# Will this change to a Trainium2 kernel pass its check?

The kernel runs 3 model parts in a row (qwen306, citri, f5) on the 8 cores of one Trainium2 chip. It is written with Tile and Bass and kept as a source tree under src/, which a build step joins into one file. The check builds it, runs it in the instruction-level simulator with the race detector on, and compares the outputs with a reference. The source before the change passes.

## The change

~~~diff
--- a/src/common/attend.py
+++ b/src/common/attend.py
@@ -44,8 +44,9 @@
             self.back[t].append(mover(nc.vector.tensor_copy(dst, src) if on_dve else nc.scalar.copy(dst, src)))
     def values(self, t):
         s, acc = self.s, self.k.arena.bank(6)[:, 0:256]
-        s.pe.need(*self.back[t], self.out.get(t - 1))
+        s.pe.need(self.out.get(t - 1))
         for kt in range(self.keys[t]):
+            s.pe.need(self.back[t][kt // 4])
             m = self.k.nc.tensor.matmul(acc, self.v[:, kt, :], self.probT[:, t % 2, 256 * kt : 256 * kt + 256], start=kt == 0, stop=kt == self.keys[t] - 1)
         self.mixed[t] = s.pe(m)
         warm(self.k, s, self.idle, 7)
--- a/src/common/kit.py
+++ b/src/common/kit.py
@@ -8,7 +8,7 @@
         self.tc, self.nc, self.ins, self.outs = tc, tc.nc, ins, outs
         self.alu = mybir.AluOpType
         self.sems = {n: tc.alloc_semaphore(f"lane_{n}") for n in LANES}
-        self.loads = [tc.alloc_semaphore(f"load{i}") for i in range(15)]
+        self.loads = [tc.alloc_semaphore(f"load{i}") for i in range(12)]
         self.arena = Arena(self.nc, stack)
         self.consts = Consts(self)
         self.stream = Stream(self)
--- a/src/f5/setup.py
+++ b/src/f5/setup.py
@@ -4,7 +4,7 @@
 ALU, ACT = mybir.AluOpType, mybir.ActivationFunctionType
 def load(k, s):
     for j, n in enumerate(("f5_cos", "f5_sin")):
-        m = s.dma(k.loads[14], k.f["cnat"][:, j], k.ins[n].rearrange("(i p) f -> p i f", p=128))
+        m = s.dma(k.loads[2], k.f["cnat"][:, j], k.ins[n].rearrange("(i p) f -> p i f", p=128))
     s.ends_at(m, k.f["cnat"])
 def tables(k, s):
     nc, f, c, ar = k.nc, k.f, k.consts, k.arena
--- a/src/qwen306/attention.py
+++ b/src/qwen306/attention.py
@@ -2,15 +2,15 @@
 from src.common.order import Section
 from src.qwen306.config import A_TILES, B_TILES
 from src.qwen306.qkv import STEPS, Qkv
-ORDER = (0, 1, 2, 3, 4, 5, 7, 6)
+ORDER = (0, 1, 2, 3, 7, 6, 5, 4)
 EARLY = 4
 BESIDE = {9: 2, 10: 3, 11: 3}
 def place_of(q, i):
     if i in A_TILES:
         j = 2 * (i - 3)
-        return q["mixS"][:, 0, j : j + 2, :, :], 2
+        return q["mixS"][:, j : j + 2, 0], 2
     j = 16 * B_TILES.index(i)
-    return q["mixS"][:, 1, :, :, j : j + 16], 8
+    return q["mixS"][:, :, 1, :, j : j + 16], 8
 def attention(k):
     nc, q, c, ar = k.nc, k.q, k.consts, k.arena
     with Section(k, "qwen_attention") as s:
--- a/src/qwen306/oproj.py
+++ b/src/qwen306/oproj.py
@@ -22,7 +22,7 @@
     x2, sq = [], []
     for m8 in range(KT):
         acc = cols(ar.bank(m8 // 4), m8 % 4).rearrange("p (h n) -> p h n", h=2)
-        pairs = [(cols(blocks(need[kk // 4][0].t, 4)[:, kk % 4, :], m8), q["mixA"][:, :, kk // 2, kk % 2, :]) for kk in range(OT)]
+        pairs = [(cols(blocks(need[kk // 4][0].t, 4)[:, kk % 4, :], m8), q["mixA"][:, kk // 2, :, kk % 2, :]) for kk in range(OT)]
         m = chain(s, acc, pairs, [need[kk // 4][1] for kk in range(OT)])
         if m8 in (3, 5, 7):
             heads, lo = s.pe(m), (0, 4, 6)[len(x2)]
--- a/src/qwen306/plan.py
+++ b/src/qwen306/plan.py
@@ -23,8 +23,8 @@
     "V": (51712, [P, 8, 128], BF16),
     "prob": (0, [P, 2, 2, 1024], BF16),
     "probT": (8192, [P, 2, 2048], BF16),
-    "mixS": (53760, [P, 2, 8, 2, 64], BF16),
-    "mixA": (57856, [P, 2, 8, 2, 64], BF16),
+    "mixS": (53760, [P, 8, 2, 2, 64], BF16),
+    "mixA": (57856, [P, 8, 2, 2, 64], BF16),
     "xo": (61952, [P, 1024], BF16),
     "xoT": (64000, [P, 8, 128], BF16),
     "x2T": (0, [P, 8, 128], F32),
--- a/src/qwen306/start.py
+++ b/src/qwen306/start.py
@@ -43,8 +43,8 @@
     ins, c = k.ins, k.consts
     with Section(k, "vectors") as s:
         vec = lambda b, names: {f"{n}{b}": ins[f"citri_{n}{b}"] for n in names}
-        c.load_rows(s, k.loads[12], {n: v for b in (0, 1) for n, v in vec(b, ("taps", "g_a", "b_a", "b_down", "b_ex", "ls")).items()}, 1)
+        c.load_rows(s, k.loads[0], {n: v for b in (0, 1) for n, v in vec(b, ("taps", "g_a", "b_a", "b_down", "b_ex", "ls")).items()}, 1)
         f5 = {f"f5_{n}": ins[f"f5_{n}"] for n in ("cond", "b_mod", "b_q", "b_k", "b_v", "b_o", "b_up", "b_down")}
         f5_load(k, s)
-        c.load_rows(s, k.loads[13], {**vec(0, ("b_up", "b_sq")), **vec(1, ("b_up", "b_sq")), **f5}, 2)
+        c.load_rows(s, k.loads[1], {**vec(0, ("b_up", "b_sq")), **vec(1, ("b_up", "b_sq")), **f5}, 2)
 
--- a/src/schedule.py
+++ b/src/schedule.py
@@ -34,10 +34,9 @@
     own_x(k)
     k.stream.fill("down2")
     vectors(k)
-    halves = [tuple(q[n][:, h].rearrange("p r h t -> p r (h t)") for n in ("mixA", "mixS")) for h in range(2)]
     with exchange(k, q["mixA"][:]) as x:
         attention(k)
-        x.all_to_all(halves, "R p S f -> S p R f")
+        x.all_to_all([tuple(q[n][:].rearrange("p r a h t -> p r (a h t)") for n in ("mixA", "mixS"))], "R p S f -> S p R f")
     turn_vectors(k)
     qmlp.own_pass(k)
     qmlp.partner_pass(k)
~~~

## Review

The change touches attention output layout, semaphore reuse in loads, the ORDER of attention tiles and the waits in values. What does src/common/attend.py wait on before each matmul and copy?

~~~text
$ cat -n src/common/attend.py | sed -n '1,75p'
1	from src.common.softmax import RowStats, exp_rows, normalize
2	from src.common.warm import warm
3	class Attention:
4	    def __init__(self, k, s, keys, tensors, stats, scores, collect, room=None, ahead=lambda u: True, dve_brings=lambda t: False, idle=0):
5	        self.k, self.s, self.keys = k, s, keys
6	        self.prob, self.probT, self.v, self.stat = (tensors[n] for n in ("prob", "probT", "V", "stat"))
7	        self.emit, self.collect, self.room, self.ahead, self.dve_brings, self.idle = scores, collect, room or self.pairs, ahead, dve_brings, idle
8	        self.rows = RowStats(self.stat[:, stats:], 2 * len(keys))
9	        self.score, self.exp, self.norm, self.turned, self.back, self.mixed, self.out, self.acc, self.chunks = ({} for _ in range(9))
10	    def p(self, u):
11	        return self.prob[:, u // 2 % 2, u % 2, 0 : 128 * self.keys[u // 2]]
12	    def pairs(self, u):
13	        return self.k.arena.psum[u % 2], (self.exp.get(u - 2),)
14	    def scores(self, u):
15	        self.acc[u], ready = self.room(u)
16	        self.s.pe.need(*ready)
17	        self.score[u] = self.s.pe(self.emit(u, self.acc[u]))
18	    def softmax(self, u):
19	        acc = self.acc[u][:, 0 : 128 * self.keys[u // 2]]
20	        self.exp[u] = exp_rows(self.k, self.s, self.rows, u, acc, self.p(u), self.score[u], self.turned.get(u // 2 - 2))
21	    def normalize(self, t):
22	        self.norm[t] = normalize(self.k, self.s, self.rows, 2 * t, [self.p(2 * t), self.p(2 * t + 1)], [self.exp[2 * t], self.exp[2 * t + 1]])
23	    def turn(self, t):
24	        s, chunks = self.s, []
25	        s.pe.need(self.norm[t])
26	        for b in range(0, self.keys[t], 4):
27	            bank = self.k.arena.bank16(4 + b // 4)
28	            s.pe.need(*(self.back[o][b // 4] for o in (t - 1, t - 2) if o in self.back and len(self.back[o]) > b // 4))
29	            for kt in range(b, min(b + 4, self.keys[t])):
30	                for h in range(2):
31	                    at = 256 * (kt - b) + 128 * h
32	                    m = self.k.nc.tensor.transpose(bank[:, at : at + 128], self.prob[:, t % 2, h, 128 * kt : 128 * kt + 128], self.k.consts.ident[:])
33	            chunks.append(s.pe(m))
34	        warm(self.k, s, self.idle, 7)
35	        self.turned[t], self.chunks[t] = chunks[-1], chunks
36	    def bring(self, t):
37	        nc, s, self.back[t] = self.k.nc, self.s, []
38	        for b in range(0, self.keys[t], 4):
39	            on_dve = b == 0 and (self.dve_brings(t) or t > len(self.keys) - 3)
40	            mover = s.dve if on_dve else s.act
41	            mover.need(self.chunks[t][b // 4], self.mixed.get(t - 2))
42	            end = min(b + 4, self.keys[t])
43	            dst, src = self.probT[:, t % 2, 256 * b : 256 * end], self.k.arena.bank16(4 + b // 4)[:, 0 : 256 * (end - b)]
44	            self.back[t].append(mover(nc.vector.tensor_copy(dst, src) if on_dve else nc.scalar.copy(dst, src)))
45	    def values(self, t):
46	        s, acc = self.s, self.k.arena.bank(6)[:, 0:256]
47	        s.pe.need(*self.back[t], self.out.get(t - 1))
48	        for kt in range(self.keys[t]):
49	            m = self.k.nc.tensor.matmul(acc, self.v[:, kt, :], self.probT[:, t % 2, 256 * kt : 256 * kt + 256], start=kt == 0, stop=kt == self.keys[t] - 1)
50	        self.mixed[t] = s.pe(m)
51	        warm(self.k, s, self.idle, 7)
52	        s.act.need(self.mixed[t])
53	        self.out[t] = self.collect(t, acc)
54	    def behind(self, t, h):
55	        if t > 0:
56	            self.turn(t - 1) if h else self.normalize(t - 1)
57	        if t > 1:
58	            self.values(t - 2) if h else self.bring(t - 2)
59	    def run(self):
60	        n = len(self.keys)
61	        for u in range(2 * n):
62	            for v in (u, u + 1):
63	                if v < 2 * n and v not in self.score and (v == u or self.ahead(v)):
64	                    self.scores(v)
65	            self.softmax(u)
66	            self.behind(u // 2, u % 2)
67	            yield u
68	        self.normalize(n - 1)
69	        self.bring(n - 2)
70	        self.turn(n - 1)
71	        self.bring(n - 1)
72	        self.values(n - 2)
73	        self.values(n - 1)
74	        ar, last = self.k.arena, n - 1
75	        self.s.ends_at(self.turned[last], self.prob, self.k.consts.ident)
~~~

Each values matmul kt now waits on back[t][kt // 4], whose index matches the bring chunk of four key tiles. How does src/qwen306/attention.py use the order, place_of and the V tiles, and which keys go to which tile?

~~~text
$ cat -n src/qwen306/attention.py | sed -n '1,80p'
1	from src.common.attend import Attention
2	from src.common.order import Section
3	from src.qwen306.config import A_TILES, B_TILES
4	from src.qwen306.qkv import STEPS, Qkv
5	ORDER = (0, 1, 2, 3, 4, 5, 7, 6)
6	EARLY = 4
7	BESIDE = {9: 2, 10: 3, 11: 3}
8	def place_of(q, i):
9	    if i in A_TILES:
10	        j = 2 * (i - 3)
11	        return q["mixS"][:, 0, j : j + 2, :, :], 2
12	    j = 16 * B_TILES.index(i)
13	    return q["mixS"][:, 1, :, :, j : j + 16], 8
14	def attention(k):
15	    nc, q, c, ar = k.nc, k.q, k.consts, k.arena
16	    with Section(k, "qwen_attention") as s:
17	        x = Qkv(k, s)
18	        def scores(u, acc):
19	            i, h = ORDER[u // 2], u % 2
20	            n = 128 * (i + 1)
21	            for c0 in range(0, n, 512):
22	                c1 = min(c0 + 512, n)
23	                nc.tensor.matmul(acc[:, c0:c1], q["qkT"][:, h, 128 * i : 128 * i + 128], q["qkT"][:, 2, c0:c1], start=True, stop=c1 < n)
24	            return nc.tensor.matmul(acc[:, n - 128 : n], c.ident[:], c.mask[:], start=False, stop=True)
25	        def collect(t, acc):
26	            dst, ns = place_of(q, ORDER[t])
27	            return s.act(nc.scalar.copy(dst, acc.rearrange("p (h s t) -> p s h t", h=2, s=ns)))
28	        def room(u):
29	            keys = x.ev_r[ORDER[u // 2]]
30	            if u < 2 * EARLY:
31	                return ar.bank(7 * (u % 2)), (keys, a.exp.get(u - 2), x.ev_t[7])
32	            return ar.psum[u % 2], (keys, a.exp.get(u - 2), a.exp.get(u - 3), x.ev_r[7], x.ev_q[7], x.ev_q[6])
33	        a = Attention(k, s, [i + 1 for i in ORDER], q, 64, scores, collect, room, lambda u: u < 2 * EARLY or 7 in x.ev_r)
34	        units = a.run()
35	        for t in range(STEPS):
36	            for _ in range(BESIDE.get(t, 0)):
37	                next(units)
38	            x.step(t)
39	        for _ in units:
40	            pass
41	        x.close()
42	        s.ends_at(a.score[15], q["qkT"], c.mask)
43	        s.ends_at(a.out[7], q["mixS"])
~~~

place_of gives the same s, h, t shape under both layouts, while tile 7 moves from step 6 to step 4 and no wait on V appears in values. When and on which engine does src/qwen306/qkv.py write V, and what are ev_r and ev_q?

~~~text
$ cat -n src/qwen306/qkv.py | sed -n '80,150p'
80	        self.pe_q[i] = s.pe(m)
81	        s.act.need(self.pe_q[i], self.sums.get(i - 2))
82	        for h in range(3):
83	            sums = s.act(nc.scalar.activation(q["junk"][:, i % 2, 128 * h : 128 * h + 128], acc[:, 128 * h : 128 * h + 128], ACT.Square, accum_out=r[:, h : h + 1]))
84	        self.sums[i] = sums
85	        s.pool.need(sums, self.ee.get(i))
86	        m = s.pool(nc.gpsimd.tensor_scalar(out=r, in0=r, scalar1=1.0 / HEAD, scalar2=self.eex[:, i : i + 1], op0=ALU.mult, op1=ALU.add))
87	        s.pool.need(m)
88	        s.pool.need(s.pool(nc.gpsimd.tensor_tensor(out=r, in0=r, in1=self.k.consts.minus_half[:].to_broadcast([128, 3]), op=ALU.pow)))
89	        self.head_r[i] = s.pool(nc.gpsimd.tensor_scalar(out=r[:, 2:3], in0=r[:, 2:3], scalar1=SCALE, scalar2=None, op0=ALU.mult))
90	    def normed(self, i):
91	        nc, q, s = self.k.nc, self.k.q, self.s
92	        acc = self.k.arena.bank(PROJECT[i % 3])
93	        s.act.need(self.head_r[i], self.roped.get(i - 2))
94	        for h in range(3):
95	            cut = slice(128 * h, 128 * h + 128)
96	            self.qk[i] = s.act(nc.scalar.activation(q["qk"][:, i % 2, cut], acc[:, cut], ACT.Identity, scale=self.ssh[:, i, h : h + 1]))
97	        s.act.need(self.rstd[i])
98	        self.ev_q[i] = s.act(nc.scalar.activation(q["V"][:, i, :], acc[:, 384:512], ACT.Identity, scale=self.rx[:, i : i + 1]))
99	    def rotate(self, i):
100	        nc, q, s = self.k.nc, self.k.q, self.s
101	        s.dve.need(self.tables, self.qk[i])
102	        qk, t1, t2, rop = (q[n][:, i % 2, :] for n in ("qk", "t1", "t2", "rop"))
103	        a, b = q["ropeA"][:, i], q["ropeB"][:, i]
104	        for h0, h1, kind in ((0, 2, 0), (2, 3, 1)):
105	            cut = lambda ap, c0, c1: ap.rearrange("p (h e) -> p h e", e=128)[:, h0:h1, c0:c1]
106	            wide = lambda ap, c0, c1: ap[:, kind : kind + 1, c0:c1].to_broadcast([128, h1 - h0, c1 - c0])
107	            nc.vector.tensor_tensor(out=cut(t1, 0, 128), in0=cut(qk, 0, 128), in1=wide(a, 0, 128), op=ALU.mult)
108	            nc.vector.tensor_tensor(out=cut(t2, 0, 64), in0=cut(qk, 64, 128), in1=wide(b, 0, 64), op=ALU.mult)
109	            m = s.dve(nc.vector.tensor_tensor(out=cut(t2, 64, 128), in0=cut(qk, 0, 64), in1=wide(b, 64, 128), op=ALU.mult))
110	        s.dve.need(m, self.pe_r.get(i - 2))
111	        self.roped[i] = s.dve(nc.vector.tensor_tensor(out=rop, in0=t1, in1=t2, op=ALU.add))
112	    def turn_heads(self, i):
113	        nc, q, s = self.k.nc, self.k.q, self.s
114	        bank = self.k.arena.bank16(TURN_HEADS)[:, 0:384]
115	        s.pe.need(self.roped[i], self.ev_r.get(i - 1))
116	        self.pe_r[i] = s.pe(turn_blocks(s, bank, [cols(q["rop"][:, i % 2, :], h) for h in range(3)]))
117	        mover, dst, src = s.act if i > 5 else s.dve, q["qkT"][:, :, 128 * i : 128 * i + 128], bank.rearrange("p (h n) -> p h n", h=3)
118	        mover.need(self.pe_r[i])
119	        self.ev_r[i] = mover(nc.scalar.copy(dst, src) if i > 5 else nc.vector.tensor_copy(dst, src))
120	    def close(self):
121	        q, s = self.k.q, self.s
122	        for name, _, _ in QKV:
123	            self.k.stream.free(s, f"w{name}", self.pe_q[7])
124	        for i in range(TILES):
125	            s.ends_at(self.roped[i], q[f"xin{i}"])
126	        s.ends_at(self.pe_q[7], q["xT"])
127	        s.ends_at(self.roped[7], *(q[n] for n in ("qk", "ropeA", "ropeB", "t1", "t2", "junk", "junkx0", "junkx1")), self.k.consts.minus_half)
128	        s.ends_at(self.pe_r[7], q["rop"])
~~~

The hazards to weigh are a count on loads[0] to [2] that other increments reach, V read before its write, banks 0 to 7 shared, and an exchange layout mismatch. How does start.py use the loads and when?

~~~text
$ cat -n src/qwen306/start.py | sed -n '1,60p'
1	from concourse import mybir
2	from src.common.order import Section
3	from src.f5.setup import load as f5_load, tables as f5_tables
4	ALU = mybir.AluOpType
5	def start(k):
6	    nc, ins, q, c = k.nc, k.ins, k.q, k.consts
7	    x = ins["qwen306_x"]
8	    load_x = lambda s, i: s.dma(k.loads[i], q[f"xin{i}"][:], x[128 * i : 128 * (i + 1), :])
9	    with Section(k, "qwen_start") as s:
10	        ident = c.build(s)
11	        rows = c.load_rows(s, k.loads[8], {n: ins[f"qwen306_{n}"] for n in ("g_qn", "g_kn", "g_m")}, 0, nc.scalar)
12	        ga = s.dma(k.loads[9], q["ga16"][:], ins["qwen306_g_a"].rearrange("(p k) -> p k", k=8), nc.scalar)
13	        xin = [load_x(s, 0)]
14	        k.stream.pump(s, "wq")
15	        k.stream.pump(s, "wv", nc.scalar)
16	        xin += [load_x(s, i) for i in range(1, 4)]
17	        nc.scalar.preload_act_table_set("natural_log_exp_and_others")
18	        load = lambda sem, out, src: s.dma(k.loads[sem], out, src.rearrange("(i p) f -> p i f", p=128))
19	        cs, sn = load(10, q["cos"][:], ins["qwen306_cos"]), load(11, q["sin"][:], ins["qwen306_sin"])
20	        xin += [load_x(s, i) for i in range(4, 8)]
21	        for i in range(8):
22	            s.ends_at(xin[i], q[f"xin{i}"])
23	        cols = c.turn_rows(s, 0, 6, (ident, rows))
24	        gain = k.arena.bank(7)[:, 0:256]
25	        for j, n in enumerate(("g_qn", "g_kn")):
26	            m = nc.tensor.matmul(gain[:, 128 * j : 128 * j + 128], *reversed(c.bias_row(n, 0, 128)), start=True, stop=True)
27	        s.act.need(s.pe(m))
28	        g = s.act(nc.scalar.copy(q["gain"][:], gain))
29	        s.ends_at(g, q["gain"])
30	        s.ends_at(cs, q["cos"])
31	        s.ends_at(sn, q["sin"])
32	        s.dve.need(ga)
33	        m = s.dve(nc.vector.tensor_copy(q["ga"][:], q["ga16"][:]))
34	        s.ends_at(m, q["ga"], q["ga16"])
35	        s.ends_at(g, k.arena.psum[3])
36	    k.stream.fill("wo3")
37	def turn_vectors(k):
38	    with Section(k, "turn_vectors") as s:
39	        for page in (1, 2):
40	            k.consts.turn_rows(s, page, 5 + page - 1, ())
41	        f5_tables(k, s)
42	def vectors(k):
43	    ins, c = k.ins, k.consts
44	    with Section(k, "vectors") as s:
45	        vec = lambda b, names: {f"{n}{b}": ins[f"citri_{n}{b}"] for n in names}
46	        c.load_rows(s, k.loads[12], {n: v for b in (0, 1) for n, v in vec(b, ("taps", "g_a", "b_a", "b_down", "b_ex", "ls")).items()}, 1)
47	        f5 = {f"f5_{n}": ins[f"f5_{n}"] for n in ("cond", "b_mod", "b_q", "b_k", "b_v", "b_o", "b_up", "b_down")}
48	        f5_load(k, s)
49	        c.load_rows(s, k.loads[13], {**vec(0, ("b_up", "b_sq")), **vec(1, ("b_up", "b_sq")), **f5}, 2)
~~~

ev_q in normed writes V on the activation engine, and loads[0] to [7] carry xin0 to xin7. How do dma and need in src/common/order.py turn a semaphore into an awaited count?

~~~text
$ cat -n src/common/order.py | sed -n '1,70p'
1	from typing import NamedTuple
2	class Mark(NamedTuple):
3	    lane: object
4	    n: int
5	class Lane:
6	    def __init__(self, engine, sem):
7	        self.engine, self.sem, self.n, self.seen = engine, sem, 0, {}
8	    def __call__(self, inst):
9	        inst.then_inc(self.sem, 1)
10	        self.n += 1
11	        return Mark(self, self.n)
12	    def need(self, *marks):
13	        for m in marks:
14	            if m is not None and self.seen.get(m.lane, 0) < m.n:
15	                self.engine.wait_ge(m.lane.sem, m.n)
16	                self.seen[m.lane] = m.n
17	class Section:
18	    def __init__(self, kit, name):
19	        self.kit, self.name, nc = kit, name, kit.nc
20	        self.pe = Lane(nc.tensor, kit.sems["pe"])
21	        self.act = Lane(nc.scalar, kit.sems["act"])
22	        self.dve = Lane(nc.vector, kit.sems["dve"])
23	        self.pool = Lane(nc.gpsimd, kit.sems["pool"])
24	        self.sp = Lane(nc.sync, kit.sems["sp"])
25	        self.dmas, self.ends, self.done = {}, {}, {}
26	    def __enter__(self):
27	        self.guard = self.kit.tc.tile_critical(name=self.name, done=self.done)
28	        self.guard.__enter__()
29	        return self
30	    def dma(self, sem, out, in_, engine=None):
31	        lane = self.dmas.setdefault(id(sem), Lane(None, sem))
32	        (engine or self.kit.nc.sync).dma_start(out=out, in_=in_).then_inc(sem, 16)
33	        lane.n += 16
34	        return Mark(lane, lane.n)
35	    def ends_at(self, mark, *tensors):
36	        for t in tensors:
37	            self.ends[id(t)] = (t, mark)
38	    def __exit__(self, *exc):
39	        if exc[0] is None:
40	            for t, mark in self.ends.values():
41	                self.done.setdefault((mark.lane.sem, mark.n), []).append(t[:])
42	            for lane in (self.pe, self.act, self.dve, self.pool, self.sp, *self.dmas.values()):
43	                if lane.n:
44	                    self.done.setdefault((lane.sem, lane.n), [])
45	        return self.guard.__exit__(*exc)
~~~

The receiving side in src/qwen306/oproj.py takes the new index order of mixA. Which layout, index order and events does oproj.py use to read mixA?

~~~text
$ cat -n src/qwen306/oproj.py | sed -n '1,60p'
1	from concourse import bass, mybir
2	from src.common.mm import blocks, chain, cols, turn_blocks
3	from src.common.norm import mean_over_width
4	from src.qwen306.config import KT, OT
5	ALU, ACT = mybir.AluOpType, mybir.ActivationFunctionType
6	def own_x(k):
7	    nc, x, xo = k.nc, k.ins["qwen306_x"], k.q["xo"]
8	    pid = nc.sync.partition_id()
9	    nc.sync.dma_start(out=xo[0:64, :], in_=x[bass.ds(pid * 64 + 384, 64), :])
10	    for j, tile in enumerate((7, 0, 1, 2)):
11	        nc.sync.dma_start(out=xo[64 + 16 * j : 80 + 16 * j, :], in_=x[bass.ds(pid * 16 + 128 * tile, 16), :])
12	def turn_own_x(k, s):
13	    nc, q, ar = k.nc, k.q, k.arena
14	    turned = s.pe(turn_blocks(s, ar.bank16(4), [cols(q["xo"], kk) for kk in range(KT)]))
15	    s.act.need(turned)
16	    s.ends_at(turned, q["xo"], k.consts.ident)
17	    return s.act(nc.scalar.copy(q["xoT"][:].rearrange("p k n -> p (k n)"), ar.bank16(4)))
18	def oproj(k, s):
19	    nc, q, c, ar = k.nc, k.q, k.consts, k.arena
20	    xo = turn_own_x(k, s)
21	    need = [k.stream.use(s, f"wo{j}") for j in range(4)]
22	    x2, sq = [], []
23	    for m8 in range(KT):
24	        acc = cols(ar.bank(m8 // 4), m8 % 4).rearrange("p (h n) -> p h n", h=2)
25	        pairs = [(cols(blocks(need[kk // 4][0].t, 4)[:, kk % 4, :], m8), q["mixA"][:, :, kk // 2, kk % 2, :]) for kk in range(OT)]
26	        m = chain(s, acc, pairs, [need[kk // 4][1] for kk in range(OT)])
27	        if m8 in (3, 5, 7):
28	            heads, lo = s.pe(m), (0, 4, 6)[len(x2)]
29	            if not x2:
30	                s.sp.need(heads)
31	            s.dve.need(heads, xo)
32	            part = lambda name: q[name][:, lo : m8 + 1, :].rearrange("p k n -> p (k n)")
33	            x2.append(s.dve(nc.vector.tensor_tensor(out=part("x2T"), in0=ar.bank(m8 // 4)[:, 128 * (lo % 4) : 128 * (m8 % 4) + 128], in1=part("xoT"), op=ALU.add)))
34	            s.act.need(x2[-1])
35	            sq.append(s.act(nc.scalar.activation(part("sqT"), part("x2T"), ACT.Square)))
36	            s.pe.need(x2[-1])
37	    acc = ar.bank(4)[:, 0:128]
38	    s.pe.need(xo)
39	    mean = mean_over_width(k, s, acc, [q["sqT"][:, i, :] for i in range(KT)], [sq[0], sq[0], sq[1], sq[2]])
40	    s.act.need(mean)
41	    r = s.act(nc.scalar.activation(q["rb"][:], acc, ACT.Ln, bias=c.eps6[:]))
42	    s.act.need(r)
43	    r = s.act(nc.scalar.activation(q["rb"][:], q["rb"][:], ACT.Exp, scale=-0.5))
44	    s.dve.need(r, x2[-1])
45	    h = [s.dve(nc.vector.scalar_tensor_tensor(out=q["h2T"][:, i, :], in0=q["x2T"][:, i, :], scalar=c.col("g_m", i), in1=q["rb"][:], op0=ALU.mult, op1=ALU.mult)) for i in range(KT)]
46	    for j in range(4):
47	        k.stream.free(s, f"wo{j}", heads)
48	    s.ends_at(heads, q["mixA"])
49	    s.ends_at(x2[-1], q["xoT"])
50	    s.ends_at(mean, q["sqT"], c.ones)
51	    s.ends_at(r, c.eps6)
52	    s.ends_at(h[-1], q["x2T"], q["h2T"], q["rb"], c.cols[0])
53	    return h
~~~

In what order does src/schedule.py run start, own_x, vectors, attention and turn_vectors?

~~~text
$ cat -n src/schedule.py | sed -n '1,80p'
1	from src.citri import output as citri_output
2	from src.citri import halo
3	from src.citri import plan as cplan
4	from src.citri.gate import gate
5	from src.citri.mix import mix
6	from src.common.arena import KEEP
7	from src.common.exchange import exchange
8	from src.f5 import attention as f5_attention
9	from src.f5 import mlp as f5_mlp
10	from src.f5 import output as f5_output
11	from src.f5 import plan as fplan
12	from src.qwen306 import mlp as qmlp
13	from src.qwen306 import output as qwen_output
14	from src.qwen306 import plan as qplan
15	from src.qwen306.attention import attention
16	from src.qwen306.oproj import own_x
17	from src.qwen306.start import start, turn_vectors, vectors
18	def plans(k):
19	    plan = k.arena.plan
20	    k.q = plan(qplan.TABLE, "q") | plan(qplan.IN_RING, "q", 0)
21	    k.t = plan(cplan.TABLE, "c") | plan(cplan.IN_RING, "c", 0)
22	    k.f = plan(fplan.TABLE, "f") | plan(fplan.KEPT, "f", KEEP)
23	    k.stream.plan(qplan.loads(k.ins))
24	    k.stream.plan(cplan.loads(k.ins), cplan.ELSEWHERE)
25	    k.stream.plan(fplan.loads(k.ins))
26	def run(k):
27	    plans(k)
28	    qwen(k)
29	    citri(k)
30	    f5(k)
31	def qwen(k):
32	    q = k.q
33	    start(k)
34	    own_x(k)
35	    k.stream.fill("down2")
36	    vectors(k)
37	    halves = [tuple(q[n][:, h].rearrange("p r h t -> p r (h t)") for n in ("mixA", "mixS")) for h in range(2)]
38	    with exchange(k, q["mixA"][:]) as x:
39	        attention(k)
40	        x.all_to_all(halves, "R p S f -> S p R f")
41	    turn_vectors(k)
42	    qmlp.own_pass(k)
43	    qmlp.partner_pass(k)
44	    with exchange(k, k.t["eA"][:]) as x:
45	        qmlp.finish(k)
46	        halo.edges(k)
47	        halo.gather(k, x)
48	def citri(k):
49	    mix(k, 0, "fup1")
50	    gate(k, 0, "fdown0")
51	    mix(k, 1, None)
52	    gate(k, 1, "fdown3")
53	def f5(k):
54	    f = k.f
55	    with exchange(k, f["hA"][:]) as x:
56	        f5_attention.enter(k)
57	        x.all_gather((f["hA"][:].rearrange("p r k t -> p r (k t)"), f["hS"][:].rearrange("p k t -> p (k t)"), "R p f -> S p R f"), hold=True)
58	    citri_output.turn_out(k)
59	    with exchange(k, f["mA"][:]) as x:
60	        f5_attention.attention(k)
61	        x.all_to_all([(f["mA"][:], f["mS"][:])], "R p S t -> S p R t")
62	    halves = [(f[f"y2all{i}"][:], f[f"y2n{i}"][:]) for i in range(2)]
63	    with exchange(k, *(out for out, _ in halves), stream="out", sems=2) as x:
64	        f5_mlp.mlp(k)
65	        qwen_output.store(k)
66	        citri_output.store(k)
67	        x.to_zero(*halves)
68	    f5_output.store(k)
~~~

Marks in order.py start at zero in each Section, so a second section on loads[0] depends on what tile_critical does with done. Which lines of the docs describe it, or describe semaphores reused between critical sections?

~~~text
$ grep -rnE 'tile_critical|done=|semaphore rac|sem_clear|reuse.*semaphore|semaphore.*reuse' docs
(library or docs, not printed)
~~~

For done=, docs/trainium-docs/programming-models/02-tile.md line 147 lets sections share a semaphore, since the values are counted from where each section begins. What must hold before a later section may increment a shared semaphore again?

~~~text
$ cat -n docs/trainium-docs/programming-models/02-tile.md | sed -n '116,178p'
(library or docs, not printed)
~~~

By 02-tile.md line 157, an increment of a semaphore listed in done= is held back until the earlier section has reached its count; line 174 excepts increments from other cores. Attention.values also serves another user; schedule.py named src/f5/attention.py. What orders the V writes and bank 6 ahead of values in that file?

~~~text
$ cat -n src/f5/attention.py | sed -n '1,80p'
1	from concourse import mybir
2	from src.common.attend import Attention
3	from src.common.mm import blocks, chain, cols, turn_blocks
4	from src.common.order import Section
5	from src.common.warm import warm
6	from src.f5.config import KT, QT, SCALE, SHIFT_A, WARM, source
7	from src.f5.norm import modulated
8	from src.f5.setup import derived
9	ALU, ACT = mybir.AluOpType, mybir.ActivationFunctionType
10	def enter(k):
11	    nc, f = k.nc, k.f
12	    with Section(k, "f5_norm") as s:
13	        d = derived(k, s)
14	        s.dve.need(d)
15	        x = k.t["y1T"][:, :, 0:64]
16	        modulated(k, s, x, x, 6, None, f["hS"], 0, SHIFT_A, 2)
17	        marks = [s.dve(nc.vector.tensor_scalar(out=f["xb"][:, i, :], in0=k.t["y1T"][:, source(i), 0:64], scalar1=f["mb"][:, i : i + 1], scalar2=None, op0=ALU.add)) for i in range(KT)]
18	        nc.scalar.preload_act_table(ACT.Exp)
19	        s.ends_at(marks[0], f["hS"])
20	        s.ends_at(marks[-1], f["xb"], k.t["y1T"], f["mb"], f["nrm"], f["mod"], f["mod1"])
21	def qkv(k, s):
22	    nc, f, c, ar = k.nc, k.f, k.consts, k.arena
23	    item, loaded = k.stream.use(s, "fqkv")
24	    warm(k, s, WARM["gather"], 7)
25	    s.pe.need(loaded)
26	    biased, out = [], []
27	    def project(j, bias, scale):
28	        m = s.pe(chain(s, ar.bank(j), [(cols(blocks(item.t, KT)[:, kk, :], j), f["hA"][:, :, kk, :]) for kk in range(KT)]))
29	        s.act.need(m)
30	        biased.append(s.act(nc.scalar.activation(f["qb"][:, j, :], ar.bank(j), ACT.Identity, bias=bias, scale=scale)))
31	        return m
32	    def rope(j):
33	        s.pe.need(biased[j])
34	        m = s.pe(nc.tensor.matmul(ar.bank(3 + j), f["turn"][:], f["qb"][:, j, :], start=True, stop=True))
35	        s.dve.need(biased[j])
36	        a = s.dve(nc.vector.tensor_tensor(out=f["t1"][:, j, :], in0=f["qb"][:, j, :], in1=f["cosT"][:], op=ALU.mult))
37	        s.dve.need(m)
38	        b = s.dve(nc.vector.tensor_tensor(out=f["t2"][:, j, :], in0=ar.bank(3 + j), in1=f["sinT"][:], op=ALU.mult))
39	        s.dve.need(a, b)
40	        out.append(s.dve(nc.vector.tensor_tensor(out=f["qkT"][:, j, :], in0=f["t1"][:, j, :], in1=f["t2"][:, j, :], op=ALU.add)))
41	    project(0, c.span("f5_b_q"), 1.0)
42	    project(1, f["bk8"][:], SCALE)
43	    rope(0)
44	    last = project(2, c.span("f5_b_v"), 1.0)
45	    rope(1)
46	    s.pe.need(biased[2])
47	    turned = s.pe(turn_blocks(s, ar.bank16(5), [cols(f["qb"][:, 2, :], i) for i in range(QT)]))
48	    s.act.need(turned)
49	    v = s.act(nc.scalar.copy(f["V"][:].rearrange("p i n -> p (i n)"), ar.bank16(5)[:, 0:512]))
50	    k.stream.free(s, "fqkv", last)
51	    s.ends_at(last, f["hA"])
52	    s.ends_at(v, f["qb"])
53	    s.ends_at(out[1], f["t1"], f["t2"], f["turn"], f["cosT"], f["sinT"], f["bk8"], c.cols[2])
54	    return out[1], v
55	def attention(k):
56	    nc, f = k.nc, k.f
57	    with Section(k, "f5_attention") as s:
58	        ready = qkv(k, s)
59	        def scores(u, acc):
60	            i, h = u // 2, 64 * (u % 2)
61	            s.pe.need(*ready)
62	            return nc.tensor.matmul(acc[:, 0:512], f["qkT"][h : h + 64, 0, 128 * i : 128 * i + 128], f["qkT"][h : h + 64, 1, :], start=True, stop=True)
63	        def collect(t, acc):
64	            for h in (0, 64):
65	                dst = f["mS"][h : h + 64, 2 * t : 2 * t + 2, :].rearrange("p s t -> p (s t)")
66	                m = s.act(nc.scalar.copy(dst, acc[h : h + 64, 2 * h : 2 * h + 128]))
67	            return m
68	        a = Attention(k, s, [QT] * QT, f, 0, scores, collect, dve_brings=lambda t: t % 2 == 0, idle=WARM["step"])
69	        for _ in a.run():
70	            pass
71	        s.ends_at(a.score[7], f["qkT"])
72	        s.ends_at(a.out[3], f["mS"])
~~~

f5 runs QT key tiles per step and its scores wait on the V copy. Which marks end PSUM, V and probT in the tail of run in attend.py?

~~~text
$ cat -n src/common/attend.py | sed -n '74,90p'
74	        ar, last = self.k.arena, n - 1
75	        self.s.ends_at(self.turned[last], self.prob, self.k.consts.ident)
76	        self.s.ends_at(self.mixed[last], self.probT, self.v)
77	        self.s.ends_at(self.norm[last], self.stat)
78	        self.s.ends_at(self.exp[2 * n - 1], ar.psum[0], ar.psum[1])
79	        self.s.ends_at(self.mixed[last], ar.psum[2])
80	        self.s.ends_at(self.out[last], ar.psum[3])
~~~

Encoding of one pair with a run of 256 elements stays open.

## Verdict

1. The change reuses loads[0] to [2], runs tiles 7, 6, 5, 4 last, waits per chunk in values, and sends mixS as one pair.
2. Semaphores: start.py line 8 puts xin0 to xin2 on loads[0] to [2]; vectors increments them again. order.py lines 40 to 44 list their final counts in done. For a semaphore listed there, 02-tile.md line 157 offsets the waits of a body by what was counted before it and holds its increments back until the earlier section has reached its count; increments from other cores are excepted (line 174). So vectors' increments cannot satisfy the xin waits early. xin loads precede vectors on nc.sync, so no cycle follows.
3. V and early tile 7: step 4 scores wait for ev_r[7], ev_q[7] and ev_q[6] (attention.py line 32), before values(4). Line 33 keeps the scores of u=8 from being emitted ahead, at u=7, while ev_r[7] does not exist. In f5, scores wait for V (lines 54, 61).
4. Chunks: back[t][kt // 4] covers the four key tiles that bring copied. The last matmul has waited for each chunk, so mixed[t] still guards probT and psum[2]. Bank 6 keeps its out[t-1] wait; banks 4 and 5 keep line 28.
5. Layout: place_of keeps shapes [8 or 2, 2, 16 or 64]; mixA becomes [source, half, head, token], and oproj indexes kk // 2, :, kk % 2, giving the former operand. Sizes stay 4096 bytes at 53760 and 57856.
6. Open: encoding of the 256-element run was not read; it is likely accepted, since f5 sends one pair likewise. The semaphore reuse weighs most and is closed. It passes.

Forecast: passes.

## The check

~~~text
tile_stack_qwen306_citri_f5.py: 34 modules, 1581 lines
Relative error of output 0 in the simulator: 2.907e-03
Relative error of output 1 in the simulator: 3.428e-03
Relative error of output 2 in the simulator: 4.257e-03
1 passed
~~~

## What the pass rests on

The check passed and answered the question of encoding as well. turn (attend.py line 28) and out[t - 1] already cover most back marks before values, except the DVE chunk of the last step. Does warm in src/common/warm.py wait on anything that covers it?

~~~text
$ cat -n src/common/warm.py | sed -n '1,20p'
1	def warm(k, s, n, bank):
2	    if n:
3	        cols = k.arena.warm[:]
4	        for _ in range(n):
5	            m = k.nc.tensor.matmul(k.arena.bank(bank), cols[:, 0:128], cols, start=True, stop=True)
6	        s.ends_at(s.pe(m), k.arena.warm, k.arena.psum[bank // 2])
~~~

Which lines does values in src/common/attend.py hold after the change?

~~~text
$ cat -n src/common/attend.py | sed -n '36,76p'
36	    def bring(self, t):
37	        nc, s, self.back[t] = self.k.nc, self.s, []
38	        for b in range(0, self.keys[t], 4):
39	            on_dve = b == 0 and (self.dve_brings(t) or t > len(self.keys) - 3)
40	            mover = s.dve if on_dve else s.act
41	            mover.need(self.chunks[t][b // 4], self.mixed.get(t - 2))
42	            end = min(b + 4, self.keys[t])
43	            dst, src = self.probT[:, t % 2, 256 * b : 256 * end], self.k.arena.bank16(4 + b // 4)[:, 0 : 256 * (end - b)]
44	            self.back[t].append(mover(nc.vector.tensor_copy(dst, src) if on_dve else nc.scalar.copy(dst, src)))
45	    def values(self, t):
46	        s, acc = self.s, self.k.arena.bank(6)[:, 0:256]
47	        s.pe.need(self.out.get(t - 1))
48	        for kt in range(self.keys[t]):
49	            s.pe.need(self.back[t][kt // 4])
50	            m = self.k.nc.tensor.matmul(acc, self.v[:, kt, :], self.probT[:, t % 2, 256 * kt : 256 * kt + 256], start=kt == 0, stop=kt == self.keys[t] - 1)
51	        self.mixed[t] = s.pe(m)
52	        warm(self.k, s, self.idle, 7)
53	        s.act.need(self.mixed[t])
54	        self.out[t] = self.collect(t, acc)
55	    def behind(self, t, h):
56	        if t > 0:
57	            self.turn(t - 1) if h else self.normalize(t - 1)
58	        if t > 1:
59	            self.values(t - 2) if h else self.bring(t - 2)
60	    def run(self):
61	        n = len(self.keys)
62	        for u in range(2 * n):
63	            for v in (u, u + 1):
64	                if v < 2 * n and v not in self.score and (v == u or self.ahead(v)):
65	                    self.scores(v)
66	            self.softmax(u)
67	            self.behind(u // 2, u % 2)
68	            yield u
69	        self.normalize(n - 1)
70	        self.bring(n - 2)
71	        self.turn(n - 1)
72	        self.bring(n - 1)
73	        self.values(n - 2)
74	        self.values(n - 1)
75	        ar, last = self.k.arena, n - 1
76	        self.s.ends_at(self.turned[last], self.prob, self.k.consts.ident)
~~~

warm adds no wait, and line 49 is the wait in values on the back copies. turn(t + 1) waits on them at line 28 before values(t), except in the last step, whose DVE chunk has no other wait on PE. Does the race detector report it without line 49?

Line 49 of src/common/attend.py orders the matmuls of values on PE after the copies that fill probT. For earlier steps turn already waited on these marks at line 28, and in the last step out[t - 1] on ACT also covers the ACT copy of chunk 1. Chunk 0 of the last step is copied by nc.vector.tensor_copy (lines 39 and 44), and nothing else makes PE wait for that DVE mark. Without line 49 the first four key tiles of tile 4 would read probT unordered with the write.

~~~diff
--- a/src/common/attend.py
+++ b/src/common/attend.py
@@ -46,7 +46,6 @@
         s, acc = self.s, self.k.arena.bank(6)[:, 0:256]
         s.pe.need(self.out.get(t - 1))
         for kt in range(self.keys[t]):
-            s.pe.need(self.back[t][kt // 4])
             m = self.k.nc.tensor.matmul(acc, self.v[:, kt, :], self.probT[:, t % 2, 256 * kt : 256 * kt + 256], start=kt == 0, stop=kt == self.keys[t] - 1)
         self.mixed[t] = s.pe(m)
         warm(self.k, s, self.idle, 7)
~~~

A data race is likely: the detector's RaceCondition should name probT of the qwen attention, between the DVE tensor_copy at line 44 and a PE matmul in values of attend.py, likely on all workers.

~~~text
tile_stack_qwen306_citri_f5.py: 34 modules, 1580 lines
E   concourse.bass_interp.WorkerRaceCondition: Worker process crashed during simulation: 1 (exit code 1), 2 (exit code 1), 3 (exit code 1), 4 (exit code 1), 5 (exit code 1), 6 (exit code 1), 7 (exit code 1), 8 (exit code 1)
E   Worker 1 raised bass_rust.RaceCondition: Single-core race (core 0)
E   READ(timed_kernel/q_probT_138) without proper synchronization with prior op WRITE(timed_kernel/q_probT_138) which is DVE instruction #151, but this READ is only synchronized with DVE instructions through #150.
E   Prior Instruction I-1358 : DVE TensorCopy wait:S[lane_pe]>=59 out=[dt.bfloat16@timed_kernel/q_probT_138_set+2048:[[4096, 128], [1, 1024]]] in=[dt.bfloat16@pair2_set:[[2048, 128], [1, 1024]]]  update:S[lane_dve]++1 layer=timed_kernel
E   Current Instruction I-1370 :  PE Matmult wait:S[lane_act]>=104 out=[dt.float32@pair3_set:[[1024, 128], [1, 256]]] in=[dt.bfloat16@timed_kernel/q_probT_138_set+2048:[[4096, 128], [1, 256]], dt.bfloat16@timed_kernel/q_V_136_set:[[1024, 128], [1, 128]]] start_tensor_calc=True stop_tensor_calc=False tile_size=(128, 128) tile_position=(0, 0)  layer=timed_kernel
E   Prior WRITE AP: PhysicalAccessPattern(ap=[[4096, 128], [1, 1024]], offset=2048, dtype=dt.bfloat16, dynamic_ap_info=None, memref='timed_kernel/q_probT_138', memsetref='timed_kernel/q_probT_138_set', shape_register=None, bass_ap=None)
E   Current READ AP: PhysicalAccessPattern(ap=[[4096, 128], [1, 256]], offset=2048, dtype=dt.bfloat16, dynamic_ap_info=None, memref='timed_kernel/q_probT_138', memsetref='timed_kernel/q_probT_138_set', shape_register=None, bass_ap=None)
E   Shadow view of prior WRITE:58
E   Shadow view of current READ:494
E   Prior Instruction Traceback:
E     File "test_sim_stack_qwen306_citri_f5.py", line 1161, in test_tile_stack_qwen306_citri_f5
E       _rtest()
E     File "test_sim_stack_qwen306_citri_f5.py", line 867, in test_tile_stack_qwen306_citri_f5
E       _ret = tile_stack_qwen306_citri_f5_kernel(tc, ins, outs)
E     File "src/main.py:12, in tile_stack_qwen306_citri_f5_kernel
E       schedule__run(common_kit__Kit(tc, ins, outs, stack))
E     File "src/schedule.py:28, in schedule__run
E       schedule__qwen(k)
E     File "src/schedule.py:38, in schedule__qwen
E       qwen306_attention__attention(k)
E     File "src/qwen306/attention.py:39, in qwen306_attention__attention
E       for _ in units:
E     File "src/common/attend.py:71, in run
E       self.bring(n - 1)
E     File "src/common/attend.py:44, in bring
E       self.back[t].append(mover(nc.vector.tensor_copy(dst, src) if on_dve else nc.scalar.copy(dst, src)))
E   Current Instruction Traceback:
E     File "test_sim_stack_qwen306_citri_f5.py", line 1161, in test_tile_stack_qwen306_citri_f5
E       _rtest()
E     File "test_sim_stack_qwen306_citri_f5.py", line 867, in test_tile_stack_qwen306_citri_f5
E       _ret = tile_stack_qwen306_citri_f5_kernel(tc, ins, outs)
E     File "src/main.py:12, in tile_stack_qwen306_citri_f5_kernel
E       schedule__run(common_kit__Kit(tc, ins, outs, stack))
E     File "src/schedule.py:28, in schedule__run
E       schedule__qwen(k)
E     File "src/schedule.py:38, in schedule__qwen
E       qwen306_attention__attention(k)
E     File "src/qwen306/attention.py:39, in qwen306_attention__attention
E       for _ in units:
E     File "src/common/attend.py:73, in run
...
E     File "src/common/attend.py:49, in values
E       m = self.k.nc.tensor.matmul(acc, self.v[:, kt, :], self.probT[:, t % 2, 256 * kt : 256 * kt + 256], start=kt == 0, stop=kt == self.keys[t] - 1)
E   caused by RuntimeError: in instruction I-1370: OpDebugInfo(OpDebugInfoData { op_name: None, tensorizer_id: None, filename: Some("tile_stack_qwen306_citri_f5.py"), lineno: Some(691), bass_funcname: Some("common_attend__Attention.values"), kernel_name: Some("test_tile_stack_qwen306_citri_f5:timed_kernel"), 
E   (The other workers' errors are in this exception's `raised`, and on stderr.)
1 failed
~~~

## Why

In src/common/attend.py, values makes PE wait on back[t][kt // 4], the mark of the bring copy that fills the probT columns read by matmul kt. With that wait removed, the run raised RaceCondition on q_probT: in the last step of the qwen attention, a PE matmul read chunk 0 unordered with the DVE tensor_copy. This run tests the presence of the wait, not its move from the whole step to each chunk. The runs do not isolate the other edits: loads[0] to loads[2] reused, the new ORDER, and the mixS and mixA layout sent as one pair; the pass covers them together. In these runs, the kernel passed where PE waited on the mark of each probT copy before the matmul reading that chunk, and raced where the last step's DVE copy had no such wait.

Read before the verdict: src/common/attend.py:1-75, src/qwen306/attention.py:1-80, src/qwen306/qkv.py:80-150, src/qwen306/start.py:1-60, src/common/order.py:1-70, src/qwen306/oproj.py:1-60, src/schedule.py:1-80, docs/trainium-docs/programming-models/02-tile.md:116-178, src/f5/attention.py:1-80, src/common/attend.py:74-90.
